# Will this change to a Trainium2 kernel pass its check?

The kernel runs 3 model parts in a row (gemma, jetmoe, whisper) on the 8 cores of one Trainium2 chip. It is written with Tile and Bass and kept as a source tree under src/, which a build step joins into one file. The check builds it, runs it in the instruction-level simulator with the race detector on, and compares the outputs with a reference. The source before the change passes.

## The change

~~~diff
--- a/src/common/exchange.py
+++ b/src/common/exchange.py
@@ -81,7 +81,7 @@
         self._sent()
         self.unread.append((lane, EVERY_PAIR, [src for _, src in every]))
         return Arrival(self, slot, EVERY_PAIR, [dst for dst, _ in every])
-    def root(self, place, src, landing, tracked=False, settle=False):
+    def root(self, place, src, landing, tracked=False):
         slot, lane, topology = self.arrivals.pop(0), None if tracked else self._lane(), self.net.topology
         self.unread_by_root += [] if tracked else [(lane, src)]
         for arm, rank in topology.arms(POOL):
@@ -93,9 +93,13 @@
             self.cc.remote_dma(
                 place(rank), src, remote_sem=slot, pid=root.pnc, routing_id=root.rid, dma_engine_mask=mask, **how
             )
-            for sent_on, source in self.unread_by_root if settle else ():
-                self.cc.wait_inc(sent_on, mask.bit_count(), acquire_for_writing=[source])
         self._sent()
+    def settle_root(self):
+        for arm, rank in self.net.topology.arms(POOL):
+            if rank:
+                count = self.net.topology.engines(arm, 0).bit_count()
+                for sent_on, source in self.unread_by_root:
+                    self.cc.wait_inc(sent_on, count, acquire_for_writing=[source])
     def _settle_oldest(self):
         lane, count, sources = self.unread.pop(0)
         self.cc.wait_inc(lane, count, acquire_for_writing=sources, block_collective=True)
--- a/src/common/plan.py
+++ b/src/common/plan.py
@@ -115,14 +115,14 @@
         "shared_rows": (6, 7),
         "gathered": (1, 2, 3, 4, 5, 7),
         "cut": ({"vector": 0, "scalar": 1}, {"vector": 2, "scalar": 3}, {"vector": 4}, {"scalar": 5}),
-        "turned": ((6, 7), (6, 7), (6, 7), (6, 7)),
-        "sums": ({"vector": 0, "scalar": 1}, {"vector": 2, "scalar": 3}, {"vector": 2}, {"scalar": 3}),
+        "turned": ((6, 7), (6, 7), (4, 5), (4, 5)),
+        "sums": ({"vector": 0, "scalar": 1}, {"vector": 2, "scalar": 3}, {"vector": 1}, {"scalar": 1}),
     },
     "whisper": {
-        "ln_rows": 5,
-        "b_qkv": 4,
-        "hT": (7, 5),
-        "x_own": 4,
+        "ln_rows": 3,
+        "b_qkv": 0,
+        "hT": (0, 2),
+        "x_own": 7,
         "qk": 6,
         "v": 7,
         "qkT": 5,
@@ -132,6 +132,8 @@
         "self_mix": 5,
         "memT": (0, 1),
         "kv": (2, 3, 4),
+        "memT_first": (0, 2),
+        "kv_first": (3, 4),
         "kv_last": (6, 7),
         "columns": (5, 6),
         "gram": 7,
--- a/src/jetmoe/combine.py
+++ b/src/jetmoe/combine.py
@@ -49,10 +49,10 @@
     for cols, ob, name in sum_places(k, g):
         k.last_sum = copy(k.nc, DVE if name == "vector" else ACT, k.near[in_batch(g)[0]][0:OWN, 0, cols], ob)
 def sum_batch(k, i):
-    for g in BATCHES[i]:
+    for n, g in enumerate(BATCHES[i]):
         start_sums(k, g)
-    k.arrivals[i].wait()
-    for g in BATCHES[i]:
+        if n == 0:
+            k.arrivals[i].wait()
         finish_sums(k, g)
         copy_sums(k, g)
 def collect(k, i):
@@ -62,7 +62,7 @@
             return near[ts(rank % 2, OWN), rank // 2, :]
         return far[0][ts(rank - IN_SBUF[i], OWN), :]
     landing = [near[:], *(rows[:, :] for rows in far)]
-    k.ex.root(place, near[0:OWN, 0, :], landing, settle=i == len(BATCHES) - 1)
+    k.ex.root(place, near[0:OWN, 0, :], landing)
 def store(k, i):
     cols, n = batch_columns(i), IN_SBUF[i] * QOWN
     out = k.out[:, cols].rearrange("(b q) f -> b q f", b=TB)
--- a/src/jetmoe/down.py
+++ b/src/jetmoe/down.py
@@ -38,6 +38,11 @@
             mm = down_matmul(k, piece[:, ts(a * cols + c, P)], fb, blk)
             sems = [ends[blk]] if fb == NF - 1 and blk in ends else []
             p.signal(mm, *(sems + [p.freed] * ((a, c) == order[-1])))
+def windows(k, g, at, n):
+    if g < LAST:
+        return k.yw[:, at : at + n]
+    at -= k.yw.shape[1]
+    return k.yw_late[:, at : at + n]
 def cut_windows(k, p, g, name):
     if name not in CUT_BANKS[g]:
         return
@@ -47,13 +52,15 @@
     sums = SUMS.of_bank(k.bank[b], n)
     for c in range(N_CORES):
         src = sums[:, :, bass.ds(k.start_of[c], WIN)].rearrange("p a (u r) -> p a u r", u=2)
-        dst = k.yw[:, at : at + n, :, c, :]
+        dst = windows(k, g, at, n)[:, :, :, c, :]
         last = nc.vector.tensor_copy(dst, src) if name == "vector" else nc.scalar.copy(dst, src)
     last.then_inc(p.cut[g], 1)
 def turn_windows(k, p, g):
     nc, ident = k.nc, k.const.ident
     first, n = GROUPS[g]
-    nc.tensor.wait_ge(p.cut[g], len(CUT_BANKS[g]))
+    for other in range(N_GROUPS):
+        if other == g or other >= LAST and g >= LAST:
+            nc.tensor.wait_ge(p.cut[other], len(CUT_BANKS[other]))
     if g == 0:
         nc.tensor.wait_ge(p.sent, TB)
     elif TURN_BANKS[g] == TURN_BANKS[g - 1]:
@@ -61,7 +68,8 @@
     for u, b in enumerate(TURN_BANKS[g]):
         tb = k.bank[b][:].bitcast(BF16)
         for a in range(n):
-            mm = nc.tensor.transpose(tb[:, ts(a, P)], k.yw[:, first + a, u].rearrange("p s r -> p (s r)"), ident[:])
+            rows = windows(k, g, first + a, 1)[:, 0, u].rearrange("p s r -> p (s r)")
+            mm = nc.tensor.transpose(tb[:, ts(a, P)], rows, ident[:])
             p.signal(mm, *[p.turned[g]] * (a == n - 1))
 def copy_rows(k, p, g, name):
     u, width = ("vector", "scalar").index(name), GROUPS[g][1] * P
@@ -96,21 +104,21 @@
                 cut_windows(k, p, g, name)
                 copy_rows(k, p, g, name)
         k.nc.gpsimd.wait_ge(p.freed, SEND_BEHIND)
+def rest_section(k, p):
+    done = {(p.full[3], 1): [k.hid, k.bank[4], k.bank[5], *piece_slots(k, FIRST, len(DOWN))]}
+    with critical(k, "rest", done):
+        down_pieces(k, p, range(FIRST, len(DOWN)))
+def last_cuts_section(k, p):
+    with critical(k, "last_cuts", {(p.cut[2], 1): [k.bank[4], k.hT], (p.cut[3], 1): [k.bank[5], k.hT]}):
+        for name in ("vector", "scalar"):
+            for g in (2, 3):
+                cut_windows(k, p, g, name)
 def last_rows_section(k, p):
-    b = k.bank
-    done = {
-        (p.rows[3], 2): [k.y_send[LAST], k.yw, k.const.ident, b[6], b[7]],
-        (p.full[3], 1): [k.hid, *piece_slots(k, FIRST, len(DOWN))],
-        (p.cut[2], 1): [b[4]],
-        (p.cut[3], 1): [b[5]],
-    }
+    done = {(p.rows[3], 2): [k.y_send[LAST], k.hT, k.const.ident, k.bank[4], k.bank[5]]}
     with critical(k, "last_rows", done):
-        down_pieces(k, p, range(FIRST, len(DOWN)))
         for g in (2, 3):
             turn_windows(k, p, g)
         for name in ("vector", "scalar"):
             for g in (2, 3):
-                cut_windows(k, p, g, name)
-            for g in (2, 3):
                 copy_rows(k, p, g, name)
 
--- a/src/jetmoe/order.py
+++ b/src/jetmoe/order.py
@@ -8,7 +8,7 @@
     evacuate_gathered, evacuate_tile, gather_tile, norm_scale, slot_scales, slot_scales_prepare, sum_squares,
     transpose_tile,
 )
-from src.jetmoe.down import down_section, last_rows_section
+from src.jetmoe.down import down_section, last_cuts_section, last_rows_section, rest_section
 from src.jetmoe.loads import keep_own_rows, load_own_gates, load_shared
 from src.jetmoe.overflow import dense, load_flag, overflow_counts, overflow_flag, overflow_limits, overflow_product
 from src.jetmoe.plan import open_exchange, place_early, place_experts, place_routed, place_send, place_start
@@ -97,9 +97,13 @@
     k.map.free("sg", "hs_all")
     shared_rows_exchange(k)
     k.arrivals = [send_rows(k, i) for i in range(LAST)]
+def rest(k):
+    rest_section(k, k.p)
+    k.map.free(*(f"slot{i}" for i in range(RING)), "routed")
+def last_cuts(k):
+    last_cuts_section(k, k.p)
 def last_rows(k):
     last_rows_section(k, k.p)
-    k.map.free(*(f"slot{i}" for i in range(RING)), "routed")
     k.arrivals.append(send_rows(k, LAST))
 def collect_first(k):
     for i in range(LAST):
--- a/src/jetmoe/plan.py
+++ b/src/jetmoe/plan.py
@@ -2,7 +2,7 @@
 from src.common.ring import Ring
 from src.common.types import F32, I32, N_CORES, P
 from src.jetmoe.config import (
-    BATCHES, CAP, D, DSL, E, FSJ, FSL, IN_SBUF, ND, NF, N_BANKS, OWN, PIECE, RING, T, TB, batch_width,
+    BATCHES, CAP, D, DSL, E, FSJ, FSL, GROUPS, IN_SBUF, LAST, ND, NF, N_BANKS, OWN, PIECE, RING, T, TB, batch_width,
 )
 def place_gates(k):
     k.gates = k.map.tile("gates", "gates", [P, TB, E])
@@ -59,7 +59,10 @@
 def place_routed(k):
     k.map.free("xT")
     k.hid = k.map.tile("routed", "hid", [P, NF, CAP])
-    k.yw = k.map.tile("routed", "yw", [P, ND, 2, N_CORES, 16])
+    early = sum(GROUPS[LAST - 1])
+    k.yw = k.map.tile("routed", "yw", [P, early, 2, N_CORES, 16])
+    late = k.hT[:].rearrange("p j s -> p (j s)")[:, 0 : (ND - early) * 2 * N_CORES * 16]
+    k.yw_late = late.rearrange("p (a u c r) -> p a u c r", u=2, c=N_CORES, r=16)
 def place_send(k):
     k.map.free("shared")
     k.y_send = [k.map.tile("send", f"y_send{i}", [P, 2, batch_width(i)]) for i in range(len(BATCHES))]
--- a/src/schedule.py
+++ b/src/schedule.py
@@ -9,8 +9,8 @@
 from src.jetmoe.config import D as D_JETMOE, EARLY, LAST, OWN, RING, TB, batch_columns
 from src.jetmoe.loads import load_gates, load_ring, weight_pieces
 from src.jetmoe.order import (
-    begin_start, collect_first, end, fall_back, first_part, fourth_part, gate_projection, gather, last_rows, last_sums,
-    last_tiles, load_counts, rows, second_part, shared_tile, third_part, turn_half, up_projection,
+    begin_start, collect_first, end, fall_back, first_part, fourth_part, gate_projection, gather, last_cuts, last_rows,
+    last_sums, last_tiles, load_counts, rest, rows, second_part, shared_tile, third_part, turn_half, up_projection,
 )
 from src.jetmoe.plan import add_slots, place_gates, place_last_bank, place_ring
 from src.whisper.config import D as D_WHISPER
@@ -94,7 +94,7 @@
         sum_batch(j, i)
         hand_on(j, i)
     handed_on = j.last_sum
-    last_rows(j)
+    rest(j)
     spread_vectors(w)
     place_middle(w)
     load_second(w, handed_on)
@@ -102,15 +102,19 @@
     collect_first(j)
     background(w)
 def whisper(j, w):
+    def expert_layer_end():
+        last_sums(j)
+        end(j)
+        place_late(w)
     place_small(w)
-    first_norm(w, lambda: last_sums(j))
-    end(j)
-    place_late(w)
-    self_attention(w)
+    first_norm(w, lambda: last_cuts(j))
+    last_rows(j)
+    self_attention(w, expert_layer_end)
     first_residual(w)
     store(j, 0)
     queries(w)
     store(j, 1)
+    j.ex.settle_root()
     store(j, 2)
     cross_half(w)
     whisper_mlp(w)
--- a/src/whisper/cross_kv.py
+++ b/src/whisper/cross_kv.py
@@ -5,7 +5,7 @@
 from src.whisper.prologue import vector_units
 def transpose(k, f, half):
     def unit():
-        pt = k.map.bank("memT", [P, 5, P], BF16, turn=half)
+        pt = k.map.bank(k.mem_banks, [P, 5, P], BF16, turn=half)
         k.last = turn(k.nc, k.const.ident, [(pt[:, a, :], k.mem[f][:, 5 * half + a :: NK]) for a in range(5)])
         dst = k.memT[:, 5 * half : 5 * half + 5, ts(f, P)]
         return lambda: copy(k.nc, (DVE, ACT)[half], dst, pt[:])
@@ -60,7 +60,7 @@
 def reads(name, pending):
     return pending[0] == "T" and name[0] != "T" and pending[1] == name[1]
 def kv_units(k):
-    k.kv_banks, turns = "kv", count()
+    turns = count()
     def bank(shape):
         return k.map.bank(k.kv_banks, shape, turn=next(turns))
     units = vector_units(k, bank)
--- a/src/whisper/order.py
+++ b/src/whisper/order.py
@@ -26,25 +26,25 @@
     feature_columns(k, k.rowsA, k.lnA, k.map.bank("ln_rows", [P, NK, 2]))()
     qkv_bias(k)
 def background(k):
+    k.mem_banks, k.kv_banks = "memT_first", "kv_first"
     k.bg = Background(k, kv_units(k), reads)
     k.late = late_loads(k)
     k.middle = middle_loads(k)
 def first_norm(k, meanwhile):
     ln1_normalize(k)
-    k.bg.run("T00 T01")
-    k.warm(3, 4)
+    k.warm(4, 3)
     ln1_transpose(k)
+    k.warm(3, 3)
     meanwhile()
-    out = residual_columns(k)
     project_qkv(k, 0)
     project_qkv(k, 1)
-    out()
     evacuate_qk(k)
     swap_c(k)
     project_qkv(k, 2)
-def self_attention(k):
+def self_attention(k, meanwhile):
     run = k.bg.run
     self_transposes(k)
+    run("T00 T01")
     self_scores(k, 0)
     self_scores(k, 1)
     evacuate_v(k)
@@ -67,6 +67,9 @@
     k.warm(1, 4)
     self_mix_c(k)
     gather_mix_c(k)
+    residual_columns(k)()
+    meanwhile()
+    k.mem_banks, k.kv_banks = "memT", "kv"
     row_tables(k)
     clear_middle_head(k)
     run("K10 K11 T21")
~~~

## Review

The diff moves the waits of the root sends from Block.root in src/common/exchange.py into a new settle_root and moves the windows of groups 2 and 3 into hT. This look reads the exchange code around that hunk: what does unread_by_root hold, and which other waits can meet the same lanes?

~~~text
$ cat -n src/common/exchange.py | sed -n '1,80p'
1	import concourse.bass as bass
2	from concourse.kernels.custom_comms import collective
3	from src.common.topology import Topology
4	from src.common.types import ALL, ALU, POOL, as_ap
5	RING = 42
6	EVERY_PAIR = 16
7	def _dims(n):
8	    return " ".join("abcd"[:n])
9	def slots(n):
10	    return dict(repeat=f"R p {_dims(n)} -> S p R {_dims(n)}")
11	def stacked(n):
12	    return dict(repeat=f"R p {_dims(n)} -> S (R p) {_dims(n)}")
13	def dealt(n):
14	    return dict(rearrange=f"R (S p) {_dims(n)} -> S (R p) {_dims(n)}")
15	class Arrival:
16	    def __init__(self, block, slot, count, landing):
17	        self.block, self.slot, self.count, self.landing = block, slot, count, landing
18	    def wait(self):
19	        self.block.cc.wait_inc(self.slot, self.count, acquire=self.landing)
20	class Exchange:
21	    STREAMS = 4
22	    def __init__(self, tc):
23	        self.tc, self.nc = tc, tc.nc
24	        self.topology = Topology(tc)
25	        self.opened = 0
26	    def open(self, outs, sends, lanes, ledger=False):
27	        block = Block(self, f"stream{self.opened % self.STREAMS}", outs, sends, lanes, ledger, first=not self.opened)
28	        self.opened += 1
29	        return block
30	    def sum_to_owners(self, parts, mine):
31	        collective(self.tc, "ReduceScatter", ALU.add, ALL, ins=[parts], outs=[mine])
32	class Block:
33	    def __init__(self, net, stream, outs, sends, lanes, ledger, first):
34	        self.net, self.nc, self.ledger = net, net.nc, ledger
35	        n = RING if first else sends + lanes
36	        self.block = net.tc.collective(
37	            replica_groups=ALL, shared_outs=[as_ap(o) for o in outs], sems=n, stream=stream
38	        )
39	        self.cc = self.block.__enter__()
40	        slots = list(self.cc.sems)[n - sends - lanes :]
41	        self.arrivals, self.lanes = slots[:sends], slots[sends:]
42	        self.unread = []
43	        self.unread_by_root = []
44	    @property
45	    def last_send(self):
46	        return self.cc.last_trigger
47	    def _sent(self):
48	        if self.block is not None:
49	            self.block.__exit__(None, None, None)
50	            self.block = None
51	    def _lane(self):
52	        if self.ledger:
53	            return self.lanes[0]
54	        lane = self.lanes.pop(0)
55	        self.lanes.append(lane)
56	        while any(u[0] is lane for u in self.unread):
57	            self._settle_oldest()
58	        return lane
59	    def everyone(self, dst, src, tracked=False, **pattern):
60	        slot, how = self.arrivals.pop(0), {}
61	        if not tracked:
62	            lane = how["local_sem"] = self._lane()
63	            self.unread.append((lane, self.nc.gpsimd.remote_dma_broadcast_local_sem_inc, [src]))
64	        count = self.cc.remote_dma_broadcast_einops(dst, src, remote_sem=slot, **how, **pattern)
65	        self._sent()
66	        return Arrival(self, slot, count, [dst])
67	    def both(self, piece):
68	        return self.swap(lambda parity: [(flip, [piece(parity)]) for flip in (1, 0)])
69	    def swap(self, moves):
70	        slot, lane, topology = self.arrivals.pop(0), self._lane(), self.net.topology
71	        for arm, rank in topology.arms(POOL):
72	            chosen, transfers = moves(rank % 2), []
73	            for n, (flip, pieces) in enumerate(chosen):
74	                peer = topology.peer(arm, rank ^ flip).pa
75	                to = [([src], [bass.Dst(dst, rid=peer.rid, pnc=peer.pnc, write_sem=slot.sem)]) for dst, src in pieces]
76	                mask = topology.share(arm, rank ^ flip, n, len(chosen))
77	                copy = dict(pieces=to, alu_op=bass.HOSTGEN_ALU_COPY)
78	                transfers.append(bass.RemoteDMATransfer(dma_engine_mask=mask, **copy))
79	            self.cc.remote_dma_fused(transfers, local_sem=lane)
80	        every = [piece for parity in range(2) for _, pieces in moves(parity) for piece in pieces]
~~~

The hunk shows that unread_by_root collects (lane, source) pairs and that _settle_oldest works on the separate list unread; line 43 starts unread_by_root empty. This look reads the rest, the root send of the hunk: which ranks wait, and on which count?

~~~text
$ cat -n src/common/exchange.py | sed -n '80,130p'
80	        every = [piece for parity in range(2) for _, pieces in moves(parity) for piece in pieces]
81	        self._sent()
82	        self.unread.append((lane, EVERY_PAIR, [src for _, src in every]))
83	        return Arrival(self, slot, EVERY_PAIR, [dst for dst, _ in every])
84	    def root(self, place, src, landing, tracked=False, settle=False):
85	        slot, lane, topology = self.arrivals.pop(0), None if tracked else self._lane(), self.net.topology
86	        self.unread_by_root += [] if tracked else [(lane, src)]
87	        for arm, rank in topology.arms(POOL):
88	            if not rank:
89	                self.cc.wait_inc(slot, topology.root_increments, acquire=landing)
90	                continue
91	            root, mask = topology.peer(arm, 0).pa, topology.engines(arm, 0)
92	            how = {} if tracked else {"local_sem": lane}
93	            self.cc.remote_dma(
94	                place(rank), src, remote_sem=slot, pid=root.pnc, routing_id=root.rid, dma_engine_mask=mask, **how
95	            )
96	            for sent_on, source in self.unread_by_root if settle else ():
97	                self.cc.wait_inc(sent_on, mask.bit_count(), acquire_for_writing=[source])
98	        self._sent()
99	    def _settle_oldest(self):
100	        lane, count, sources = self.unread.pop(0)
101	        self.cc.wait_inc(lane, count, acquire_for_writing=sources, block_collective=True)
102	    def release(self, tile):
103	        name = tile[:].tensor.name
104	        while any(src.tensor.name == name for u in self.unread for src in u[2]):
105	            self._settle_oldest()
106	    def settle(self):
107	        if self.ledger:
108	            total, sources = sum(u[1] for u in self.unread), [src for u in self.unread for src in u[2]]
109	            self.unread = [(self.lanes[0], total, sources)]
110	        while self.unread:
111	            self._settle_oldest()
~~~

Lines 84 to 98 show that each rank but the root waited inside the arm after its last send, with the mask of that arm; settle_root waits in a second arm loop. This look reads src/common/topology.py, named at line 3: do arms and engines in that file work a second time with the same count?

~~~text
$ cat -n src/common/topology.py | sed -n '1,75p'
1	from concourse.libnrt import ArmIdentity
2	from concourse.replica_groups import get_dma_mask_from_physical
3	from src.common.types import N_CORES
4	N_ARMS = 128
5	class Topology:
6	    def __init__(self, tc):
7	        self.tc = tc
8	        cores = [ArmIdentity(i, n=N_ARMS) for i in range(N_ARMS)]
9	        self.by_logical = {core.logical: core for core in cores}
10	        (self.root_increments,) = {
11	            sum(self.engines(self.by_logical[chip + r], 0).bit_count() for r in range(1, N_CORES))
12	            for chip in range(0, N_ARMS, N_CORES)
13	        }
14	    def arms(self, *engines):
15	        for arm in self.tc.SwitchCoreId(list(engines), n=N_ARMS):
16	            yield arm, arm.logical % N_CORES
17	    def peer(self, arm, rank):
18	        return self.by_logical[arm.logical - arm.logical % N_CORES + rank]
19	    def engines(self, arm, rank):
20	        return get_dma_mask_from_physical(arm.pa.phys, self.peer(arm, rank).pa.phys)
21	    def share(self, arm, rank, part, parts):
22	        n = 16 // parts
23	        mask = ((1 << n) - 1) << (part * n)
24	        assert self.engines(arm, rank) & mask == mask, (arm.logical, rank, part)
25	        return mask
~~~

The diff changes the order of the wait and the sums in sum_batch of src/jetmoe/combine.py and drops the settle argument in collect. This look, which follows from that hunk, reads the file: which banks do start_sums and finish_sums use, and what would the new loop wait for?

~~~text
$ cat -n src/jetmoe/combine.py | sed -n '1,78p'
1	from src.common.exchange import dealt
2	from src.common.handover import store_on_root
3	from src.common.matmul import copy, product, turn_out
4	from src.common.types import ACT, ALU, BF16, DVE, F32, P, SP, ts
5	from src.jetmoe.config import BATCHES, CAP, E, GROUPS, IN_SBUF, OWN, QOWN, SUM_BANKS, TB, WIN, batch_columns, in_batch
6	def owned_mask(k):
7	    k.mask_own = k.map.tile("route", "mask_own", [OWN, E], BF16)
8	    k.nc.vector.tensor_scalar(k.mask_own[:], k.gates_own[:], 0.0, None, ALU.not_equal)
9	def owned_products(k):
10	    for i, (lhsT, rhs) in enumerate(((k.own_before[:], k.total[:]), (k.lower[0:OWN, 0:OWN], k.mask_own[:]))):
11	        product(k.nc, k.route_ps[0:OWN, 32 + i * E : 32 + (i + 1) * E], lhsT, rhs)
12	def owned_positions(k):
13	    k.own_pos = k.map.tile("route", "own_pos", [OWN, 2, E], F32)
14	    copy(k.nc, DVE, k.own_pos[:].rearrange("m a e -> m (a e)"), k.route_ps[0:OWN, 32 : 32 + 2 * E])
15	def weigh_rows(k):
16	    nc, tile = k.nc, k.map.tile
17	    ext, loc, r1, weight = (tile("route", name, [OWN, E], F32) for name in ("ext", "loc", "r1", "weight"))
18	    nc.vector.tensor_scalar(ext[:], k.own_pos[:, 0, :], float(CAP - WIN), 0.0, ALU.subtract, ALU.max)
19	    nc.vector.tensor_tensor(loc[:], k.own_pos[:, 1, :], ext[:], ALU.add)
20	    nc.vector.scalar_tensor_tensor(r1[:], loc[:], 1.0, k.mask_own[:], ALU.add, ALU.mult)
21	    copy(nc, DVE, weight[:], k.gates_own[:])
22	    k.q = tile("route", "q", [OWN, 2, E, 16], BF16)
23	    index = k.iota1[0:OWN, 0:WIN].rearrange("p (u r) -> p u r", u=2)
24	    for e in range(E):
25	        nc.vector.tensor_scalar(
26	            k.q[:, :, e, :], index, r1[:, e : e + 1], weight[:, e : e + 1], ALU.is_equal, ALU.mult
27	        )
28	def weigh_turn(k):
29	    turn_out(k, "weigh", ACT, k.weigh[:], [k.q[:, u].rearrange("p e r -> p (e r)") for u in range(2)])
30	def send_rows(k, i):
31	    return k.ex.everyone(k.y_recv[i][:], k.y_send[i][:], tracked=i == 0, **dealt(2))
32	def sum_places(k, g):
33	    width, (_, at) = GROUPS[g][1] * P // len(SUM_BANKS[g]), in_batch(g)
34	    for n, (name, b) in enumerate(SUM_BANKS[g].items()):
35	        yield slice(at + n * width, at + (n + 1) * width), k.bank[b][0:OWN, 0:width], name
36	def start_sums(k, g):
37	    at = batch_columns(in_batch(g)[0]).start
38	    for cols, ob, _ in sum_places(k, g):
39	        sx = k.sx[:, at + cols.start : at + cols.stop]
40	        k.nc.tensor.matmul(ob, k.pair[:], sx, start=True, stop=False, skip_group_check=True)
41	def finish_sums(k, g):
42	    rows = k.y_recv[in_batch(g)[0]]
43	    for cols, ob, _ in sum_places(k, g):
44	        for u in range(2):
45	            k.nc.tensor.matmul(
46	                ob, k.weigh[:, u, :], rows[:, u, cols], start=False, stop=u == 1, skip_group_check=True
47	            )
48	def copy_sums(k, g):
49	    for cols, ob, name in sum_places(k, g):
50	        k.last_sum = copy(k.nc, DVE if name == "vector" else ACT, k.near[in_batch(g)[0]][0:OWN, 0, cols], ob)
51	def sum_batch(k, i):
52	    for g in BATCHES[i]:
53	        start_sums(k, g)
54	    k.arrivals[i].wait()
55	    for g in BATCHES[i]:
56	        finish_sums(k, g)
57	        copy_sums(k, g)
58	def collect(k, i):
59	    near, far = k.near[i], k.far[i]
60	    def place(rank):
61	        if rank < IN_SBUF[i]:
62	            return near[ts(rank % 2, OWN), rank // 2, :]
63	        return far[0][ts(rank - IN_SBUF[i], OWN), :]
64	    landing = [near[:], *(rows[:, :] for rows in far)]
65	    k.ex.root(place, near[0:OWN, 0, :], landing, settle=i == len(BATCHES) - 1)
66	def store(k, i):
67	    cols, n = batch_columns(i), IN_SBUF[i] * QOWN
68	    out = k.out[:, cols].rearrange("(b q) f -> b q f", b=TB)
69	    near = [(out[b, 0:n, :].rearrange("(a q) f -> q a f", q=2 * QOWN), k.near[i][b:P:TB, :, :]) for b in range(TB)]
70	    far = [(out[:, n:P, :], rows[:, :].rearrange("(q b) f -> b q f", b=TB)) for rows in k.far[i]]
71	    store_on_root(k, {SP: near + far})
~~~

Topology masks are computed from the arm and a rank, so settle_root repeats the same arm masks; combine.py lines 32 to 50 take banks from SUM_BANKS, and sum_batch at lines 51 to 57 puts every start of the batch before the arrival wait, while the new loop places finish and copy of one group before start of the next. This look reads src/jetmoe/down.py, changed by the diff: which waits guard the windows, banks and rows?

~~~text
$ cat -n src/jetmoe/down.py | sed -n '1,80p'
1	import concourse.bass as bass
2	from src.common.matmul import copy
3	from src.common.steps import critical, step
4	from src.common.types import ACT, BF16, DVE, N_CORES, P, ts
5	from src.jetmoe.config import (
6	    COMPLETE, CUT_BANKS, DOWN, DOWN_BANKS, GROUPS, LAST, NF, N_BANKS, N_GROUPS, N_PIECES, PER_BANK, SEND_BEHIND, SUMS, TB,
7	    TURN_BANKS, WIN, in_batch,
8	)
9	from src.jetmoe.routed import slots_matmul
10	from src.jetmoe.shared import shared_down_products, take_shared_rows
11	def down_place(blk):
12	    return next((b, blk - first) for b, (first, n) in enumerate(DOWN_BANKS) if first <= blk < first + n)
13	def down_matmul(k, w, fb, blk):
14	    b, slot = down_place(blk)
15	    return slots_matmul(
16	        k, SUMS.one(k.bank[b:], slot), w, k.hid[:, fb, :],
17	        first=fb == 0, start=fb == 0 and slot == 0, stop=fb == NF - 1,
18	    )
19	def down_order(n):
20	    _, rows, col, cols = DOWN[n]
21	    groups = [GROUPS[g] for g in range(N_GROUPS) if COMPLETE[g] == n]
22	    spans = [range(first - col, first - col + count) for first, count in groups] or [range(cols)]
23	    return [(a, c) for span in spans for a in range(rows) for c in span]
24	def see_hidden(k, p, banks):
25	    if banks > p.seen:
26	        k.nc.tensor.wait_ge(p.upped, banks)
27	        p.seen = banks
28	def down_pieces(k, p, pieces):
29	    for n in pieces:
30	        row, _, col, cols = DOWN[n]
31	        piece = k.ring.take(k.nc.tensor, 2 * N_PIECES + n)
32	        order = down_order(n)
33	        ends = {sum(GROUPS[g]) - 1: p.full[g] for g in range(N_GROUPS) if COMPLETE[g] == n}
34	        for a, c in order:
35	            fb, blk = row + a, col + c
36	            need = max(down_place(blk)[0], fb // PER_BANK) + 1
37	            see_hidden(k, p, need)
38	            mm = down_matmul(k, piece[:, ts(a * cols + c, P)], fb, blk)
39	            sems = [ends[blk]] if fb == NF - 1 and blk in ends else []
40	            p.signal(mm, *(sems + [p.freed] * ((a, c) == order[-1])))
41	def cut_windows(k, p, g, name):
42	    if name not in CUT_BANKS[g]:
43	        return
44	    nc, b = k.nc, CUT_BANKS[g][name]
45	    at, n = DOWN_BANKS[b]
46	    getattr(nc, name).wait_ge(p.full[g], 1)
47	    sums = SUMS.of_bank(k.bank[b], n)
48	    for c in range(N_CORES):
49	        src = sums[:, :, bass.ds(k.start_of[c], WIN)].rearrange("p a (u r) -> p a u r", u=2)
50	        dst = k.yw[:, at : at + n, :, c, :]
51	        last = nc.vector.tensor_copy(dst, src) if name == "vector" else nc.scalar.copy(dst, src)
52	    last.then_inc(p.cut[g], 1)
53	def turn_windows(k, p, g):
54	    nc, ident = k.nc, k.const.ident
55	    first, n = GROUPS[g]
56	    nc.tensor.wait_ge(p.cut[g], len(CUT_BANKS[g]))
57	    if g == 0:
58	        nc.tensor.wait_ge(p.sent, TB)
59	    elif TURN_BANKS[g] == TURN_BANKS[g - 1]:
60	        nc.tensor.wait_ge(p.rows[g - 1], 2)
61	    for u, b in enumerate(TURN_BANKS[g]):
62	        tb = k.bank[b][:].bitcast(BF16)
63	        for a in range(n):
64	            mm = nc.tensor.transpose(tb[:, ts(a, P)], k.yw[:, first + a, u].rearrange("p s r -> p (s r)"), ident[:])
65	            p.signal(mm, *[p.turned[g]] * (a == n - 1))
66	def copy_rows(k, p, g, name):
67	    u, width = ("vector", "scalar").index(name), GROUPS[g][1] * P
68	    i, at = in_batch(g)
69	    src, dst = k.bank[TURN_BANKS[g][u]][:].bitcast(BF16)[:, 0:width], k.y_send[i][:, u, at : at + width]
70	    step(getattr(k.nc, name), [(p.turned[g], u + 1)], lambda: copy(k.nc, (DVE, ACT)[u], dst, src), p.rows[g])
71	FIRST = COMPLETE[1] + 1
72	SHARED_BEHIND = {n: n - 1 for n in range(1, TB + 1)}
73	TURN_BEHIND = COMPLETE[0] + 2
74	def piece_slots(k, first, end):
75	    return k.ring.holding(2 * N_PIECES + first, 2 * N_PIECES + end)
76	def down_section(k, p):
77	    b = k.bank
78	    done = {
79	        (p.sent, TB): [k.s_send, k.hs_all, k.wsd],
80	        (p.rows[0], 2): [k.y_send[0], b[0], b[1]],
~~~

This look, from the import of BATCHES, SUM_BANKS and GROUPS at line 5 of combine.py, reads src/jetmoe/config.py: what are the groups, batches and bank maps that the plan entries cut, turned and sums become?

~~~text
$ cat -n src/jetmoe/config.py | sed -n '1,60p'
1	from src.common.matmul import Accumulators
2	from src.common.plan import BANKS
3	from src.common.types import EIGHT, N_CORES, P
4	T = 512
5	TB = T // P
6	D = 2048
7	ND = D // P
8	E = 8
9	F = 2816
10	NF = F // P
11	FS = 1408
12	FSL = FS // N_CORES
13	FSA, FSB = P, FSL - P
14	FSJ = FSL // 16
15	DSL = D // N_CORES
16	OWN = T // N_CORES
17	QOWN = OWN // TB
18	EPS = 1e-5
19	CAP = 168
20	WIN = 32
21	STRIDE = 170
22	PER_BANK = 3
23	SUMS = Accumulators(PER_BANK, CAP, STRIDE)
24	N_BANKS = 8
25	UNIT = 2048
26	PIECE = 2 * UNIT
27	N_PIECES = ND * F // PIECE
28	BLOCKS_PER_PIECE = PIECE // P
29	RING = 11
30	EARLY = 5
31	BLOCKS_BEFORE = 11
32	GROUPS = ((0, 6), (6, 4), (10, 3), (13, 3))
33	N_GROUPS = len(GROUPS)
34	DOWN_BANKS = ((0, 3), (3, 3), (6, 2), (8, 2), (10, 3), (13, 3))
35	CUT_BANKS, TURN_BANKS, SUM_BANKS = (BANKS["jetmoe"][name] for name in ("cut", "turned", "sums"))
36	BATCHES = ((0,), (1,), (2, 3))
37	LAST = 2
38	IN_SBUF = (2, 4, 8)
39	DOWN = (
40	    [(r, 2, 0, 16) for r in range(0, 10, 2)]
41	    + [(r, 4, 0, 6) for r in range(10, 22, 4)]
42	    + [(r, 6, 6, 4) for r in range(10, 22, 6)]
43	    + [(r, 4, 10, 6) for r in range(10, 22, 4)]
44	)
45	COMPLETE = (7, 9, 12, 12)
46	SEND_BEHIND = 2 * N_PIECES + COMPLETE[1]
47	def input_shard_spec():
48	    return {
49	        "w_gate": (EIGHT, None, None),
50	        "w_up": (EIGHT, None, None),
51	        "w_down": (EIGHT, None, None),
52	        "w_sg": (None, EIGHT),
53	        "w_su": (None, EIGHT),
54	        "w_sd": (None, EIGHT),
55	    }
56	def batch_columns(i):
57	    first, (last, n) = GROUPS[BATCHES[i][0]][0], GROUPS[BATCHES[i][-1]]
58	    return slice(first * P, (last + n) * P)
59	def batch_width(i):
60	    return batch_columns(i).stop - batch_columns(i).start
~~~

Config lines 32 to 36 give GROUPS 2 and 3 three blocks each from 10 and 13, so the new late tile begins at block 10; the sums of groups 2 and 3 then both name bank 1, and start follows copy in the loop. Which tiles do down_section and last_rows_section declare as used, and does yw of the early groups stand there?

~~~text
$ cat -n src/jetmoe/down.py | sed -n '77,118p'
77	    b = k.bank
78	    done = {
79	        (p.sent, TB): [k.s_send, k.hs_all, k.wsd],
80	        (p.rows[0], 2): [k.y_send[0], b[0], b[1]],
81	        (p.rows[1], 2): [k.y_send[1], b[2], b[3], b[6], b[7], k.yw, k.const.ident],
82	        (p.full[1], 1): [b[4], b[5], k.hid, *piece_slots(k, 0, FIRST)],
83	    }
84	    with critical(k, "down", done):
85	        for n in range(FIRST):
86	            down_pieces(k, p, [n])
87	            if n in SHARED_BEHIND:
88	                see_hidden(k, p, N_BANKS)
89	                shared_down_products(k, p, SHARED_BEHIND[n])
90	            if n == TURN_BEHIND:
91	                turn_windows(k, p, 0)
92	        turn_windows(k, p, 1)
93	        take_shared_rows(k, p)
94	        for name in ("vector", "scalar"):
95	            for g in (0, 1):
96	                cut_windows(k, p, g, name)
97	                copy_rows(k, p, g, name)
98	        k.nc.gpsimd.wait_ge(p.freed, SEND_BEHIND)
99	def last_rows_section(k, p):
100	    b = k.bank
101	    done = {
102	        (p.rows[3], 2): [k.y_send[LAST], k.yw, k.const.ident, b[6], b[7]],
103	        (p.full[3], 1): [k.hid, *piece_slots(k, FIRST, len(DOWN))],
104	        (p.cut[2], 1): [b[4]],
105	        (p.cut[3], 1): [b[5]],
106	    }
107	    with critical(k, "last_rows", done):
108	        down_pieces(k, p, range(FIRST, len(DOWN)))
109	        for g in (2, 3):
110	            turn_windows(k, p, g)
111	        for name in ("vector", "scalar"):
112	            for g in (2, 3):
113	                cut_windows(k, p, g, name)
114	            for g in (2, 3):
115	                copy_rows(k, p, g, name)
~~~

The diff puts yw_late into hT of the expert layer and moves frees of routed. This look greps the tile names, map frees, the critical helper and the register table over src/: where is hT placed and freed, and what else uses it?

~~~text
$ grep -rnE '\bhT\b|map\.free\(|def critical|def free|start_of|"routed"|def place_late|def place_middle' src
src/jetmoe/dispatch.py:8:    junk = k.hT[:].rearrange("p j s -> p (j s)")[:, 0:D]
src/jetmoe/dispatch.py:51:            k.hT[:, j, :], gather_place(k, j), k.gT[:, j : j + 1], k.slot_rstd[:], ALU.mult, ALU.mult
src/jetmoe/down.py:49:        src = sums[:, :, bass.ds(k.start_of[c], WIN)].rearrange("p a (u r) -> p a u r", u=2)
src/jetmoe/route.py:69:    k.start_of = [0, *load_values(k, k.starts[0:1, 1:E], [DVE, ACT], 0, CAP - WIN, CLAMPED)]
src/jetmoe/order.py:48:    k.map.free("route")
src/jetmoe/order.py:97:    k.map.free("sg", "hs_all")
src/jetmoe/order.py:102:    k.map.free(*(f"slot{i}" for i in range(RING)), "routed")
src/jetmoe/order.py:112:    k.map.free("rows", "early", "send", "arrive")
src/jetmoe/plan.py:40:    k.hT = m.tile("rows", "hT", [P, ND, CAP])
src/jetmoe/plan.py:60:    k.map.free("xT")
src/jetmoe/plan.py:61:    k.hid = k.map.tile("routed", "hid", [P, NF, CAP])
src/jetmoe/plan.py:62:    k.yw = k.map.tile("routed", "yw", [P, ND, 2, N_CORES, 16])
src/jetmoe/plan.py:64:    k.map.free("shared")
src/jetmoe/routed.py:37:                k, SUMS.one(k.bank, f), w, k.hT[:, j, :],
src/jetmoe/routed.py:70:    used = [k.hsT, k.hs_last, k.sg_last, k.rstd, k.const.ident, k.sg, k.hT, k.gT, k.slot_rstd, *k.bank]
src/jetmoe/routed.py:82:    done = {(p.started, 1): [k.hid, *k.bank, *slots], (p.upped, N_BANKS): [k.sg, k.hT]}
src/whisper/plan.py:37:def place_middle(k):
src/whisper/plan.py:54:    k.hT = m.tile("small", "hT", [P, NK, T])
src/whisper/plan.py:65:def place_late(k):
src/whisper/self_attn.py:12:    accumulate(k.nc, ps, [(k.hT[:, a, :], k.w_qkv[n][:, a, :]) for a in range(NK)])
src/whisper/layer_norm.py:20:    pt = k.map.bank("hT", [P, 6, T], BF16)
src/whisper/layer_norm.py:21:    pt2 = k.map.bank("hT", [P, 4, T], BF16, turn=1)
src/whisper/layer_norm.py:25:        affine(k.nc, DVE if a < 6 else ACT, k.hT[:, a, :], places[a], k.lnA[:, a, 0:1], k.lnA[:, a, 1:2])
src/schedule.py:74:    g.map.free("rows")
src/schedule.py:75:    j.map.free("hidden")
src/schedule.py:77:    j.map.free("keep", "temp")
src/gemma/order_mlp.py:76:        k.map.free("work")
src/gemma/order_mlp.py:77:    k.map.free(f"hid{t}")
src/gemma/order_mlp.py:79:        k.map.free("wo", "w0", "w1_down")
src/gemma/order_mlp.py:84:    k.map.free("keep", "mine")
src/gemma/plan.py:67:        k.map.free(f"hid{t}")
src/gemma/loads.py:41:    k.map.free(f"w{g}")
src/gemma/loads.py:46:    k.map.free(old or region)
src/common/arena.py:44:    def free(self, *regions):
src/common/plan.py:49:    "routed": (_GEMMA["w0"][0], 16384),
src/common/plan.py:72:    "kv": _on("routed", 0, 16384),
src/common/plan.py:124:        "hT": (7, 5),
src/common/steps.py:2:def critical(k, name, done):
~~~

This look follows the hunks in src/common/plan.py: which banks do the two plans give the expert layer and Whisper, so that overlaps of banks 1, 4 and 5 can be worked out?

~~~text
$ cat -n src/common/plan.py | sed -n '76,155p'
76	    "late1": _on("rows", 0, 12288),
77	    "residual2": _on("rows", 12288, 3968),
78	    "late2": _on("arrive", 0, 8192),
79	}
80	PLAN = {"all": _ALL, "gemma": _GEMMA, "jetmoe": _JETMOE, "whisper": _WHISPER}
81	BANKS = {
82	    "gemma": {
83	        "xT": (0, 1, 6),
84	        "k": 2,
85	        "v": 3,
86	        "q": (4, 5),
87	        "rot": 7,
88	        "scores": 6,
89	        "pT": 1,
90	        "mix": 7,
91	        "g_a2": 0,
92	        "g_m2": 2,
93	        "y": (2, 3),
94	        "row_y": 1,
95	        "row_x": 7,
96	        "row_z": 0,
97	        "sum_y": 0,
98	        "sum_x": 6,
99	        "sum_z": 0,
100	        "x1T": 0,
101	        "r2": 6,
102	        "w_gate": (4, 2),
103	        "w_up": (5, 3),
104	        "w_gate_section": (0, 2, 4),
105	        "w_up_section": (1, 3, 5),
106	        "y2": (6, 7),
107	    },
108	    "jetmoe": {
109	        "route": 5,
110	        "weigh": 4,
111	        "all": tuple(range(N_BANKS)),
112	        "x_turned": 6,
113	        "shared": 0,
114	        "shared_turned": 6,
115	        "shared_rows": (6, 7),
116	        "gathered": (1, 2, 3, 4, 5, 7),
117	        "cut": ({"vector": 0, "scalar": 1}, {"vector": 2, "scalar": 3}, {"vector": 4}, {"scalar": 5}),
118	        "turned": ((6, 7), (6, 7), (6, 7), (6, 7)),
119	        "sums": ({"vector": 0, "scalar": 1}, {"vector": 2, "scalar": 3}, {"vector": 2}, {"scalar": 3}),
120	    },
121	    "whisper": {
122	        "ln_rows": 5,
123	        "b_qkv": 4,
124	        "hT": (7, 5),
125	        "x_own": 4,
126	        "qk": 6,
127	        "v": 7,
128	        "qkT": 5,
129	        "qkcT": 7,
130	        "self_scores": (6, 5, 7),
131	        "self_pT": 6,
132	        "self_mix": 5,
133	        "memT": (0, 1),
134	        "kv": (2, 3, 4),
135	        "kv_last": (6, 7),
136	        "columns": (5, 6),
137	        "gram": 7,
138	        "cq_rows": 0,
139	        "cq_gb": 5,
140	        "cq": 7,
141	        "cqT": 7,
142	        "cqcT": 5,
143	        "cross_scores": (0, 3),
144	        "cross_pT": (0, 1, 3, 4),
145	        "norm": 0,
146	        "cross_mix": (2, 5),
147	        "upgb": 4,
148	        "x2T": 7,
149	        "up": (0, 1, 2, 3, 4),
150	        "spread3": 6,
151	        "down": (7, 5, 0),
152	        "reduce": 4,
153	    },
154	}
~~~

Down.py line 81 declares yw done in down_section; plan.py line 119 put the last sums in banks 2 and 3, where memT held 0 and 1. Open hazards: shared lanes, since collect_first now precedes the last send_rows; banks 1, 4 and 5; bytes of hT. How many lanes are opened, who takes or settles them, and which argument of warm is its bank?

~~~text
$ grep -rnE '\bex\.|\.open\(|lanes=|[^_]collect\(|sum_batch\(|warm|last_sums\(|def end|last_bank|\.block_of|store\(j|def hand_on|"late1"|"early"' src
src/jetmoe/overflow.py:93:    k.warm(FETCH_PAD, 0)
src/jetmoe/shared.py:39:        k.ex.everyone(
src/jetmoe/shared.py:61:    k.ex.everyone(sx, k.s_send[:], tracked=True, rearrange="R (S i) b f -> S (i b) R f").wait()
src/jetmoe/order.py:27:    k.warm = Warm(k, make_zeros(k, "zeros"), lambda bank: k.bank[bank])
src/jetmoe/order.py:106:        collect(k, i)
src/jetmoe/order.py:107:def last_sums(k):
src/jetmoe/order.py:108:    sum_batch(k, LAST)
src/jetmoe/order.py:109:    collect(k, LAST)
src/jetmoe/order.py:110:def end(k):
src/jetmoe/order.py:111:    k.ex.settle()
src/jetmoe/order.py:112:    k.map.free("rows", "early", "send", "arrive")
src/jetmoe/plan.py:14:    k.gates_own = m.tile("early", "gates_own", [OWN, E])
src/jetmoe/plan.py:15:    k.lower = m.tile("early", "lower", [P, P])
src/jetmoe/plan.py:16:    k.iota1 = m.tile("early", "iota1", [P, CAP], F32)
src/jetmoe/plan.py:17:    k.before = m.tile("early", "before", [P, E + 1])
src/jetmoe/plan.py:18:    k.pair = m.tile("early", "pair", [P, OWN])
src/jetmoe/plan.py:19:    k.is_mine = m.tile("early", "is_mine", [P, E], F32)
src/jetmoe/plan.py:20:    k.total = m.tile("early", "total", [P, E])
src/jetmoe/plan.py:21:    k.gT = m.tile("early", "gT", [P, ND], F32)
src/jetmoe/plan.py:22:    k.pos1 = m.tile("early", "pos1", [P, TB, E], F32)
src/jetmoe/plan.py:23:    k.pick = m.tile("early", "pick", [P, TB, CAP])
src/jetmoe/plan.py:24:    k.starts = m.tile("early", "starts", [1, E + 1], I32)
src/jetmoe/plan.py:25:    k.weigh = m.tile("early", "weigh", [P, 2, OWN])
src/jetmoe/plan.py:26:    k.groups = m.tile("early", "groups", [P, N_CORES + 1])
src/jetmoe/plan.py:27:    k.limit = m.tile("early", "limit", [N_CORES + 1, 1], F32)
src/jetmoe/plan.py:28:    k.flag = m.tile("early", "flag", [1, 1], I32)
src/jetmoe/plan.py:29:    k.ssq = m.tile("early", "ssq", [P, TB], F32)
src/jetmoe/plan.py:30:    k.rstd = m.tile("early", "rstd", [P, TB], F32)
src/jetmoe/plan.py:47:def place_last_bank(k):
src/jetmoe/plan.py:68:    k.ex = k.net.open(landing, sends=3 + 2 * len(BATCHES) + len(hand_over) * 2, lanes=7)
src/jetmoe/combine.py:31:    return k.ex.everyone(k.y_recv[i][:], k.y_send[i][:], tracked=i == 0, **dealt(2))
src/jetmoe/combine.py:51:def sum_batch(k, i):
src/jetmoe/combine.py:58:def collect(k, i):
src/jetmoe/combine.py:65:    k.ex.root(place, near[0:OWN, 0, :], landing, settle=i == len(BATCHES) - 1)
src/whisper/cross_attn.py:14:    full = k.map.tile("late1", "cq_full", [2, CW], F32)
src/whisper/cross_attn.py:29:    tmp = k.map.tile("late1", "cq_tmp", [T, CW], F32)
src/whisper/cross_attn.py:105:    k.ex.everyone(k.CO[:], k.cmixO[:], **slots(1)).wait()
src/whisper/cross_attn.py:106:    k.ex.everyone(k.CM[:], k.cmixC[:], **slots(1)).wait()
src/whisper/cross_attn.py:111:    k.ex.both(half).wait()
src/whisper/cross_kv.py:84:    k.ex.swap(moves).wait()
(105 lines in all)
~~~

The grep shows seven lanes, ex.settle at order.py line 111 and warm(FETCH_PAD, 0), whose second argument is likely the bank; lane reuse was cut off at forty lines. From the hunk in src/whisper/order.py: which background units run between last_rows and last_sums, before the bank lists switch?

~~~text
$ cat -n src/whisper/order.py | sed -n '14,86p'
14	    down, exchange_partials, final_residual, fold_up, gather_output, mlp, reduce_columns, store,
15	)
16	from src.whisper.prologue import clear_middle_head, constants, core_registers, qkv_bias, residual_columns, row_tables
17	from src.whisper.self_attn import (
18	    evacuate_qk, evacuate_v, gather_mix_c, gather_mix_o, project_qkv, self_mix_c, self_mix_o, self_mix_transpose,
19	    self_scores, self_softmax, self_transposes, self_transposes_c, swap_c,
20	)
21	def before_x(k):
22	    k.nc.scalar.preload_act_table_set("natural_log_exp_and_others")
23	    constants(k)
24	    core_registers(k)
25	def spread_vectors(k):
26	    feature_columns(k, k.rowsA, k.lnA, k.map.bank("ln_rows", [P, NK, 2]))()
27	    qkv_bias(k)
28	def background(k):
29	    k.bg = Background(k, kv_units(k), reads)
30	    k.late = late_loads(k)
31	    k.middle = middle_loads(k)
32	def first_norm(k, meanwhile):
33	    ln1_normalize(k)
34	    k.bg.run("T00 T01")
35	    k.warm(3, 4)
36	    ln1_transpose(k)
37	    meanwhile()
38	    out = residual_columns(k)
39	    project_qkv(k, 0)
40	    project_qkv(k, 1)
41	    out()
42	    evacuate_qk(k)
43	    swap_c(k)
44	    project_qkv(k, 2)
45	def self_attention(k):
46	    run = k.bg.run
47	    self_transposes(k)
48	    self_scores(k, 0)
49	    self_scores(k, 1)
50	    evacuate_v(k)
51	    run("k_bias K00a K01a")
52	    k.warm(2, 0)
53	    self_softmax(k, 0)
54	    self_softmax(k, 1)
55	    self_mix_transpose(k, (0, 1))
56	    k.warm(1, 0)
57	    self_mix_o(k)
58	    gather_mix_o(k)
59	    run("K00b")
60	    self_transposes_c(k)
61	    run("T10")
62	    self_scores(k, 2)
63	    run("T11")
64	    self_softmax(k, 2)
65	    run("K01b T20")
66	    self_mix_transpose(k, (2,))
67	    k.warm(1, 4)
68	    self_mix_c(k)
69	    gather_mix_c(k)
70	    row_tables(k)
71	    clear_middle_head(k)
72	    run("K10 K11 T21")
73	    k.stream.behind(k.middle[0], k.last)
74	def first_residual(k):
75	    run = k.bg.run
76	    run("M0 own K20")
77	    k.res1 = residual(k, "residual", k.xb, 4, 0, "res1")
78	    o_projection(k, lambda: run("K21 T30"), lambda: run("T31"))
79	def queries(k):
80	    bg = k.bg
81	    bg.run("norms K30")
82	    k.stream.behind(k.middle[1], k.last)
83	    bg.run("T40 K31")
84	    fold_cq(k)
85	    bg.loads += k.late
86	    bg.run("T41 M2")
~~~

Lines 50 to 73 start k_bias, K00a and K01a, finish K00b and K01b later, and the change gives these units two banks, 3 and 4, where kv gave three. From the hunk of src/whisper/cross_kv.py: does a bank stay held from K00a to K00b?

~~~text
$ cat -n src/whisper/cross_kv.py | sed -n '1,80p'
1	from itertools import count
2	from src.common.matmul import accumulate, affine, copy, turn
3	from src.common.types import ACT, ALU, BF16, DVE, P, ts
4	from src.whisper.config import HF, NF, NK
5	from src.whisper.prologue import vector_units
6	def transpose(k, f, half):
7	    def unit():
8	        pt = k.map.bank("memT", [P, 5, P], BF16, turn=half)
9	        k.last = turn(k.nc, k.const.ident, [(pt[:, a, :], k.mem[f][:, 5 * half + a :: NK]) for a in range(5)])
10	        dst = k.memT[:, 5 * half : 5 * half + 5, ts(f, P)]
11	        return lambda: copy(k.nc, (DVE, ACT)[half], dst, pt[:])
12	    return unit
13	def k_heads(k, f, n, bank):
14	    cell = {}
15	    dst, bias = k.kn[:, HF * n + 128 * f : HF * n + 128 * f + 128], k.b_ckf[:, n : n + 1]
16	    cols = slice(192 * n, 192 * n + 128)
17	    def multiply(half):
18	        pairs = [(k.w_ck[half][:, a, cols], k.memT[:, 5 * half + a, ts(f, P)]) for a in range(5)]
19	        k.last = accumulate(k.nc, cell["ps"][:], pairs, first=half == 0, last=half == 1)
20	    def first():
21	        cell["ps"] = bank([P, P])
22	        multiply(0)
23	    def second():
24	        multiply(1)
25	        ps = cell["ps"]
26	        if n == 0:
27	            return lambda: k.nc.vector.tensor_scalar(out=dst, in0=ps[:], scalar1=bias, scalar2=None, op0=ALU.add)
28	        return lambda: affine(k.nc, ACT, dst, ps[:], 1.0, bias)
29	    def whole():
30	        first()
31	        return second()
32	    return first, second, whole
33	def k_middle(k, f, bank):
34	    def unit():
35	        ps = bank([P, P])
36	        for a in range(NK):
37	            for b in range(2):
38	                k.nc.tensor.matmul(
39	                    ps[64 * b : 64 * b + 64, :], lhsT=k.w_ck[a // 5][:, a % 5, 128:192],
40	                    rhs=k.memT[:, a, ts(f + b, P)], start=a == 0, stop=a == NK - 1,
41	                )
42	        def out():
43	            for b in range(2):
44	                half = slice(64 * b, 64 * b + 64)
45	                affine(k.nc, ACT, k.kco[0:64, ts(f + b, P)], ps[half, :], 1.0, k.b_ckf[half, 2:3])
46	        return out
47	    return unit
48	def v_frames(k, f, bank):
49	    cell = {}
50	    def pairs(half):
51	        return [(k.memT[:, 5 * half + a, ts(f, P)], k.w_cv[half][:, a, :]) for a in range(5)]
52	    def first():
53	        cell["ps"] = bank([P, 320])
54	        k.last = accumulate(k.nc, cell["ps"][:], pairs(0), last=False)
55	    def second():
56	        ps = cell["ps"]
57	        k.last = accumulate(k.nc, ps[:], pairs(1), first=False)
58	        return lambda: k.nc.vector.tensor_tensor(out=k.vn[:, f, :], in0=ps[:], in1=k.b_cvb[:], op=ALU.add)
59	    return first, second
60	def reads(name, pending):
61	    return pending[0] == "T" and name[0] != "T" and pending[1] == name[1]
62	def kv_units(k):
63	    k.kv_banks, turns = "kv", count()
64	    def bank(shape):
65	        return k.map.bank(k.kv_banks, shape, turn=next(turns))
66	    units = vector_units(k, bank)
67	    for f in range(NF):
68	        v = v_frames(k, f, bank)
69	        for n in range(2):
70	            units[f"T{f}{n}"] = transpose(k, f, n)
71	            for part, unit in zip(("a", "b", ""), k_heads(k, f, n, bank)):
72	                units[f"K{f}{n}{part}"] = unit
73	            units[f"V{f}{n}"] = v[n]
74	        if f % 2 == 0:
75	            units[f"M{f}"] = k_middle(k, f, bank)
76	    return units
77	def swap_k(k, lo, hi):
78	    at = slice(128 * lo, 128 * hi)
79	    def moves(par):
80	        other = (1 - par) * HF
~~~

The lines show that K00a keeps its bank until K00b through cell and that K01a returns no copy. They do not show when the copy of k_bias is emitted. Still open: that order, the bytes and names of place_late, lane users cut off by the grep, and the bank rule of warm. Does the changed kernel pass?

## Verdict

1. The change puts the late windows in hT, turns them in banks 4 and 5, sums groups 2 and 3 in bank 1, and delays the last sums and the root waits.
2. Windows: early is 6+4=10; the late tile needs (16-10)*2*8*16=1536 of 16*168=2688 columns. The grep shows hT of the expert layer otherwise in dispatch.py and routed.py; "rows" is freed in end, order.py 112. Closed.
3. Turning overwrites banks 4 and 5: turn_windows for group 2 now waits for cut[2] and cut[3]; group 3 also waits for rows[2], down.py 59-60. Closed.
4. Bank 1: the loop emits copy_sums of group 2 before start_sums of group 3, on one tile. memT_first (0,2) and kv_first (3,4) leave bank 1 alone. Tile likely orders the two groups.
5. Root waits: settle_root repeats the arm mask for each pair of unread_by_root. Seven lanes are opened; root 0, root 1, the last rows and root 2 take four successive ones. Earlier lane users were not all printed; open, weighed small.
6. The greatest risk is two kv banks: k_bias and K01a share bank 3. K00a lies between and returns nothing, so the copy of k_bias likely comes first. After the switch K10 takes turn 3, bank 2. Open.
7. place_late now follows most of self_attention; whether a tile of it is needed earlier is open. On balance the change likely passes.

Forecast: passes.

## The check

~~~text
tile_stack_gemma_jetmoe_whisper_b.py: 50 modules, 3264 lines
Relative error of output 0 in the simulator: 7.878e-03
Relative error of output 1 in the simulator: 8.921e-03
Relative error of output 2 in the simulator: 1.002e-02
1 passed
~~~

## What the pass rests on

The changed kernel passes, with errors of 7.878e-03, 8.921e-03 and 1.002e-02. The bank choice of the last sums looks decisive: bank 1 stays outside memT_first and kv_first. From map.bank in the diff, this look asks: how does src/common/arena.py hand a bank to a later tile, and what remains of the earlier one?

~~~text
$ grep -rnE . src/common/arena.py
1:from src.common.plan import BANKS, BANK_BYTES, N_BANKS, PLAN, SBUF_BYTES
2:from src.common.types import BF16, F32, I32
3:_BYTES = {BF16: 2, F32: 4, I32: 4}
4:_ALIGN = 32
5:def bytes_of(shape, dtype):
6:    size = _BYTES[dtype]
7:    for n in shape[1:]:
8:        size *= n
9:    return -(-size // _ALIGN) * _ALIGN
10:class Arena:
11:    def __init__(self, sbuf, psum):
12:        self.sbuf, self.psum = sbuf, psum
13:        self.claims = {}
14:        self.names = set()
15:        self.bank_tiles = 0
16:    def claim(self, layer, region):
17:        key = layer, region
18:        if key not in self.claims:
19:            start, size = PLAN[layer][region]
20:            assert start % _ALIGN == 0 and start + size <= SBUF_BYTES, key
21:            for other, (lo, hi, _) in self.claims.items():
22:                assert start + size <= lo or hi <= start, f"{key} lies on {other}, which is not free"
23:            self.claims[key] = [start, start + size, 0]
24:        return self.claims[key]
25:    def tile(self, layer, region, name, shape, dtype):
26:        claim, size = self.claim(layer, region), bytes_of(shape, dtype)
27:        start, end, used = claim
28:        assert start + used + size <= end, f"{layer} {region}: no room for {name}, {used} + {size} of {end - start}"
29:        assert (layer, name) not in self.names, f"two tiles of {layer} are named {name}"
30:        self.names.add((layer, name))
31:        claim[2] += size
32:        return self.sbuf.tile(list(shape), dtype, name=f"{layer}_{name}", offset=start + used)
33:    def bank(self, layer, bank, shape, dtype, name):
34:        assert 0 <= bank and bank + -(-bytes_of(shape, dtype) // BANK_BYTES) <= N_BANKS
35:        self.bank_tiles += 1
36:        return self.psum.tile(list(shape), dtype, name=f"{layer}_{name}_{self.bank_tiles}", offset=bank * BANK_BYTES)
37:class Space:
38:    def __init__(self, arena, layer):
39:        self.arena, self.layer = arena, layer
40:    def tile(self, region, name, shape, dtype=BF16):
(52 lines in all)
~~~

This look asks, from the calls of critical in down.py: what does src/common/steps.py make of the done table?

~~~text
$ grep -rnE . src/common/steps.py
1:from src.common.types import ALU, as_ap
2:def critical(k, name, done):
3:    return k.tc.tile_critical(name=name, done={key: [as_ap(tile) for tile in tiles] for key, tiles in done.items()})
4:def step(engine, waits, issue, raises=None):
5:    for sem, value in waits:
6:        engine.wait_ge(sem, value)
7:    done = issue()
8:    return done if raises is None else done.then_inc(raises, 1)
9:def gated(nc, func, out, gate, up, scale, scratch, sems=None):
10:    scaled, active, other = scratch
11:    pe, dve, act = sems or (None, None, None)
12:    def behind(*waits):
13:        return waits if sems else ()
14:    def multiply(waits, dst, a, b):
15:        step(nc.vector, waits, lambda: nc.vector.tensor_tensor(out=dst, in0=a, in1=b, op=ALU.mult), dve)
16:    multiply(behind((pe, 1)), scaled, gate, scale)
17:    step(nc.scalar, behind((dve, 1)), lambda: nc.scalar.activation(out=active, in_=scaled, func=func), act)
18:    multiply(behind((pe, 2)), other, up, scale)
19:    multiply(behind((act, 1), (dve, 2)), out, active, other)
~~~

Arena line 36 makes a psum tile at the offset of the bank, with no free before it, so a later bank tile likely waits for the slot of the older one; steps.py shows that the done table goes to tile_critical, not how sections wait. That leaves the bank choice. What does the check say when T01 takes bank 1 before the last sums use it?

The last sums of groups 2 and 3 still use k.bank[1] of the expert layer, now after most of self_attention. T01, run before that, allocates its psum tile at the second entry of memT_first, since transpose passes turn=half. With 2 there, bank 1 stays with the expert layer. With 1 there, the tile of T01 likely waits for the release of k.bank[1], whose last use is in last_sums, later on the same tensor engine. Neither can proceed, so Tile's scheduler should stop at the build with a deadlock on tile slots.

~~~diff
--- a/src/common/plan.py
+++ b/src/common/plan.py
@@ -132,7 +132,7 @@
         "self_mix": 5,
         "memT": (0, 1),
         "kv": (2, 3, 4),
-        "memT_first": (0, 2),
+        "memT_first": (0, 1),
         "kv_first": (3, 4),
         "kv_last": (6, 7),
         "columns": (5, 6),
~~~

A deadlock at the build is likely: Tile's scheduler should report a wait for the tile slot of a memT_first bank tile of Whisper at bank 1, because the bank tile of the expert layer is still needed by last_sums. The simulator should never run.

~~~text
tile_stack_gemma_jetmoe_whisper_b.py: 50 modules, 3264 lines
E   concourse.bass_interp.DeadlockException: Deadlock detected!
E   Tile whisper_memT_first_125_8179 (needed by I-8180, InstMatmult from src/common/matmul.py:28) is waiting for a slot of tag 'offset=2048 bytes=2048 bufs=1 align_bytes=32' of pool 'psum' (bufs=1); all of that tag's slots are held by jetmoe_all_104_4101.
E   If the tiles on a line above must be live at the same time, raise bufs= for their tag or give some of them another tag.
E   If tiles on the same bytes must be live at the same time, give one of them other bytes, for example with offset= or a larger ring window.
Core 0 deadlocked waiting for tile slot whisper_memT_first_125_8179 (space=PSUM, bytes=262144, tag=Some("offset=2048 bytes=2048 bufs=1 align_bytes=32_psum_98")) in I-8180
(cores stuck: [0]; every core's waits and its program are in check.log)
1 failed
~~~

## Why

In src/common/plan.py the changed "sums" entry puts the sums of groups 2 and 3 in bank 1, and self_attention now runs the units T00 and T01 before last_sums. With memT_first (0, 2), T01 takes bank 2 and the check passed. With (0, 1), the only difference, the build stopped in a deadlock of Tile's scheduler: whisper_memT_first_125_8179 waited for the slot at offset 2048, held by jetmoe_all_104_4101. This pair of runs isolates the second entry of memT_first alone, the bank of T01 and T11; the late windows in hT, the turns in banks 4 and 5, the two kv banks and settle_root passed together, and no run isolates them. In these runs, the versions that passed kept the memory transposes run before the last sums off the banks of those sums, and the version that put T01 on such a bank failed.

Read before the verdict: src/common/exchange.py:1-80, src/common/exchange.py:80-130, src/common/topology.py:1-75, src/jetmoe/combine.py:1-78, src/jetmoe/down.py:1-80, src/jetmoe/config.py:1-60, src/jetmoe/down.py:77-118, src/common/plan.py:76-155, src/whisper/order.py:14-86, src/whisper/cross_kv.py:1-80.
